# Will this change to a Trainium2 kernel pass its check?

The kernel runs 3 model parts in a row (amd135, samvit, qwen05) on the 8 cores of one Trainium2 chip. It is written with Tile and Bass and kept as a source tree under src/, which a build step joins into one file. The check builds it, runs it in the instruction-level simulator with the race detector on, and compares the outputs with a reference. The source before the change passes.

## The change

~~~diff
--- a/src/amd135/config.py
+++ b/src/amd135/config.py
@@ -1,5 +1,5 @@
 LAYERS = 2
-LOADS = 9
+LOADS = 6
 EPS = 1e-6
 PAIRS = 6
 GROUPS = 3
--- a/src/amd135/finish.py
+++ b/src/amd135/finish.py
@@ -1,10 +1,5 @@
 from src.amd135.config import LAYERS
 from src.common import exchange, sends
-from src.common.kinds import ALU
-def residual(k, r, last):
-    t, s = k.t, k.s
-    k.dve.wait_ge(s.dn, r + 1)
-    k.dve.tensor_tensor(t.xb[:] if last else t.x[:], t.x[:], t.pair(2)[:, 0:768], ALU.add).then_inc(s.x, 1)
 def hand_over(k, value):
     t, s = k.t, k.s
     k.pool.wait_ge(s.x, value)
--- a/src/amd135/mlp.py
+++ b/src/amd135/mlp.py
@@ -1,38 +1,33 @@
-from src.amd135.plan import down, hidden
+from src.amd135.plan import down, gate, up
 from src.common.kinds import ACT, ALU
 from src.common.pe import flips, wide
 from src.common.stream import row
-BLOCKS = 4
+UNITS = 4
 def emit(k, r):
-    gate_up(k, r, 0)
-    gate_up(k, r, 1)
-    turn(k, r, 0)
-    for j in range(BLOCKS):
-        if j + 2 < BLOCKS:
-            gate_up(k, r, j + 2)
-        if j + 1 < BLOCKS and j + 2 >= BLOCKS:
-            turn(k, r, j + 1)
-        product(k, r, j)
-        if j + 2 < BLOCKS:
-            turn(k, r, j + 1)
+    for j in range(UNITS):
+        gate_up(k, r, j)
+        if j:
+            turn(k, r, j - 1)
+    turn(k, r, UNITS - 1)
+    product(k, r, 1)
+    product(k, r, 0)
     act(k, r)
     dve(k, r)
 def gate_up(k, r, j):
     t, s, pe = k.t, k.s, k.pe
     if j >= 2:
         pe.wait_ge(s.hid, 4 * r + j - 1)
-    elif j == 0:
-        pe.wait_ge(s.ht, 4 * r + 3)
-    for side, base in enumerate((3, 5)):
+        pe.wait_ge(s.hx, 8 * r + 8)
+    for side, place in enumerate((gate, up)):
         for c in range(6):
-            n, at = hidden(r, base, c)
+            n, at = place(r, c)
             if j == 0:
-                if side == 0 and c == 3:
-                    pe.wait_ge(s.ht, 4 * r + 4)
-                if c % 3 == 0:
+                if side == 0 and c % 3 == 0:
+                    pe.wait_ge(s.ht, 4 * r + 3 + c // 3)
+                if c == 0:
                     pe.wait_ge(s.ld[n % 10], 32 * (n // 10 + 1))
-            out = t.bank(2 * (j % 2) + side)
-            last = pe.matmul(out, t.hT[:, c], row(k, n, at + 512 * j, 512), start=c == 0, stop=c == 5)
+            rows = (t.hT, t.hB)[j // 2][:, c]
+            last = pe.matmul(t.bank(2 * (j % 2) + side), rows, row(k, n, at + 512 * (j % 2), 512), start=c == 0, stop=c == 5)
         last.then_inc(s.gu, 1)
 def turn(k, r, j):
     t, s = k.t, k.s
@@ -40,37 +35,39 @@
     if j >= 2:
         k.pe.wait_ge(s.hT2, 4 * r + j - 1)
     flips(k.pe, t.bank16(6 + j % 2), t.hid[:, j % 2], 0, 4, t.eye[:, 0], 4).then_inc(s.th, 1)
-def product(k, r, j):
+def product(k, r, side):
     t, s, pe = k.t, k.s, k.pe
-    pe.wait_ge(s.hT2, 4 * r + j + 1)
-    for c in range(4 * j, 4 * j + 4):
+    pe.wait_ge(s.hT2, 4 * r + 4)
+    for c in range(8):
         n, at = down(r, c)
-        if c % 8 == 0:
+        if side == 1 and c == 0:
             pe.wait_ge(s.ld[n % 10], 32 * (n // 10 + 1))
-        last = wide(pe, t.pair(2), t.hidT[:, c], row(k, n, at, 768), c == 0, c == 15)
-    if j == BLOCKS - 1:
-        last.then_inc(s.dn, 1)
+        last = wide(pe, t.pair(2 * side), t.hidT[:, 8 * side + c], row(k, n, at, 768), c == 0, c == 7)
+    last.then_inc(s.dn, 1)
 def act(k, r):
     t, s, a = k.t, k.s, k.act
     a.wait_ge(s.rs, 2 * r + 2)
     a.wait_ge(s.hk, 8 * r)
-    for j in range(BLOCKS + 1):
-        if j < BLOCKS:
+    for j in range(UNITS + 1):
+        if j < UNITS:
             a.wait_ge(s.gu, 8 * r + 2 * j + 1)
             if 4 * r + j >= 2:
                 a.wait_ge(s.hid, 4 * r + j - 1)
-            a.activation(t.sg[:, j % 2], t.bank(2 * (j % 2)), ACT.Silu, scale=t.stat[:, 1:2]).then_inc(s.sg, 1)
+            if j == 2:
+                a.wait_ge(s.rx, r + 1)
+            over = (t.stat[:, 1:2], t.rB[:])[j // 2]
+            a.activation(t.sg[:, j % 2], t.bank(2 * (j % 2)), ACT.Silu, scale=over).then_inc(s.sg, 1)
         if j:
             a.wait_ge(s.th, 4 * r + j)
             dst = t.hidT[:, 4 * j - 4 : 4 * j].rearrange("p c n -> p (c n)")
             a.copy(dst, t.bank16(6 + (j - 1) % 2)[:, 0:512]).then_inc(s.hT2, 1)
 def dve(k, r):
     t, s, v = k.t, k.s, k.dve
-    for j in range(BLOCKS):
+    for j in range(UNITS):
         v.wait_ge(s.gu, 8 * r + 2 * j + 2)
         v.wait_ge(s.sg, 4 * r + j + 1)
         if 4 * r + j >= 2:
             v.wait_ge(s.th, 4 * r + j - 1)
-        up = t.bank(2 * (j % 2) + 1)
-        v.scalar_tensor_tensor(t.hid[:, j % 2, 0:512], up, t.stat[:, 1:2], t.sg[:, j % 2], ALU.mult, ALU.mult).then_inc(s.hid, 1)
+        up_, over = t.bank(2 * (j % 2) + 1), (t.stat[:, 1:2], t.rB[:])[j // 2]
+        v.scalar_tensor_tensor(t.hid[:, j % 2, 0:512], up_, over, t.sg[:, j % 2], ALU.mult, ALU.mult).then_inc(s.hid, 1)
 
--- a/src/amd135/plan.py
+++ b/src/amd135/plan.py
@@ -3,10 +3,12 @@
 WK, WQ, WV, WO = 0, 6, 12, 18
 def narrow(r, c):
     return LOADS * r + c // 8, 768 * (c % 8)
-def hidden(r, base, c):
-    return LOADS * r + base + c // 3, 2048 * (c % 3)
+def gate(r, c):
+    return LOADS * r + 3, 1024 * c
+def up(r, c):
+    return LOADS * r + 4, 1024 * c
 def down(r, c):
-    return LOADS * r + 7 + c // 8, 768 * (c % 8)
+    return LOADS * r + 5, 768 * c
 def loads(k, r):
     w = {n: rows(k.ins["amd135_w_" + n][r], 6) for n in ("q", "k", "v", "gate", "up")}
     wo, wd = chunks(k.ins["amd135_w_o"][r]), blocks(k.ins["amd135_w_down"][r], 512)
@@ -14,10 +16,8 @@
     yield (0, w["q"][:, 2:6]), (4 * 768, w["v"][:, 0:4])
     yield (0, w["v"][:, 4:6]), (2 * 768, wo)
     for name in ("gate", "up"):
-        for c in (0, 3):
-            yield (0, w[name][:, c : c + 2]), (2 * 2048, w[name][:, c + 2 : c + 3])
-    for j in (0, 2):
-        yield (0, wd[j]), (4 * 768, wd[j + 1])
+        yield (0, w[name][:, 0:3]), (3 * 1024, w[name][:, 3:6])
+    yield (0, wd[0]), (4 * 768, wd[1])
 def used(s, r):
-    return [(s.qkv, 3 * r + 2), (s.qkv, 3 * r + 3), (s.o, r + 1)] + [(s.gu, 8 * r + 8)] * 4 + [(s.dn, r + 1)] * 2
+    return [(s.qkv, 3 * r + 2), (s.qkv, 3 * r + 3), (s.o, r + 1), (s.gu, 8 * r + 8), (s.gu, 8 * r + 8), (s.dn, 2 * r + 2)]
 
--- a/src/amd135/qkv.py
+++ b/src/amd135/qkv.py
@@ -6,6 +6,7 @@
 def products(k, r):
     t, s, pe = k.t, k.s, k.pe
     ready = -1
+    pe.wait_ge(s.po, r)
     for i, (first, pair) in enumerate(((WK, 0), (WQ, 2), (WV, 1))):
         for c in range(6):
             if i == 0 and c in (0, 3):
--- a/src/common/arena.py
+++ b/src/common/arena.py
@@ -45,14 +45,18 @@
     ("stat", [16], F32, None),
     ("lnst", [16], F32, None),
     ("hank32", [6, 352], BF, "@hidT"),
+    ("hB", [6, P], BF, "@kr"),
+    ("rB", [1], F32, None),
+    ("pr", [768], F32, "@mix"),
+    ("po", [768], F32, "@ra"),
     ("xs", [768], BF, "@qr"),
     ("kp", [2, 768], BF, "@kt"),
     ("vp", [2, 780], BF, "@kt+3072"),
     ("kn", [4, 1024], BF, "@kg"),
     ("kpos", [4, 8, P], BF, "@vg"),
-    ("xq", [896], BF, "@ra"),
-    ("pgh", [8, 14], BF, "@rb+256"),
-    ("pgx", [8, 14], F32, "@rb+512"),
+    ("xq", [896], BF, "@kg+8192"),
+    ("pgh", [8, 14], BF, "@kg+10240"),
+    ("pgx", [8, 14], F32, "@kg+10496"),
     ("yq", [8, 112], F32, "@kt"),
     ("qx", [7, 2], F32, "@pT"),
     ("qa", [7, 2], F32, "@pT+64"),
--- a/src/common/consts.py
+++ b/src/common/consts.py
@@ -11,7 +11,7 @@
 ]
 TURNS, NROWS = 21, 23
 NVEC = 85
-BROWS = [("samvit_b_v", 0, 1), ("samvit_b_o", 1, 1), ("samvit_b_up", 2, 4), ("samvit_b_down", 6, 1)]
+BROWS = [("samvit_b_v", 0, 1), ("samvit_b_o", 1, 1), ("samvit_b_up", 2, 2), ("samvit_b_down", 4, 1)]
 def token(i, core):
     return 128 * (i // 16) + 16 * core + i % 16
 def tables(nc):
--- /dev/null
+++ b/src/common/halves.py
@@ -0,0 +1,25 @@
+from src.common import sends
+from src.common.kinds import ALU
+def swap_rows(k, i, rms):
+    t, s = k.t, k.s
+    flat = lambda ap: ap[:].rearrange("p c n -> p (c n)")
+    jobs = [(flat(t.hB), flat(t.hT), s.hx, 8)]
+    if rms:
+        k.pool.wait_ge(s.rs, 2 * i + 2)
+        jobs.append((t.rB[:], t.stat[:, 1:2], s.rx, 1))
+    k.pool.wait_ge(s.ht, 4 * i + 4)
+    sends.to_neighbour(k, jobs, s.lhx)
+def send_part(k, i):
+    t, s = k.t, k.s
+    k.act.wait_ge(s.dn, 2 * i + 1)
+    k.act.copy(t.po[:], t.pair(2)[:, 0:768]).then_inc(s.po, 1)
+    k.pool.wait_ge(s.po, i + 1)
+    sends.to_neighbour(k, [(t.pr[:], t.po[:], s.px, 16)], s.lpx)
+def residual(k, i, out):
+    t, s, v = k.t, k.s, k.dve
+    v.wait_ge(s.dn, 2 * i + 2)
+    v.tensor_tensor(t.x[:], t.x[:], t.pair(0)[:, 0:768], ALU.add).then_inc(s.xr, 1)
+    v.wait_ge(s.xr, i + 1)
+    v.wait_ge(s.px, 16 * i + 16)
+    v.tensor_tensor(out, t.x[:], t.pr[:], ALU.add).then_inc(s.x, 1)
+
--- a/src/common/norm.py
+++ b/src/common/norm.py
@@ -3,6 +3,8 @@
 def rms(k, n, need, gains, eps):
     t, s = k.t, k.s
     k.act.wait_ge(s.x, need)
+    if n and n % 2 == 0:
+        k.act.wait_ge(s.lpx, 8 * n)
     k.act.activation(t.ra[:], t.x[:], ACT.Square, scale=768.0**-0.5, accum_out=t.stat[:, 0:1]).then_inc(s.ss, 1)
     k.dve.wait_ge(s.x, need)
     k.dve.tensor_copy(t.xb[:], t.x[:]).then_inc(s.xb, 1)
--- a/src/common/sends.py
+++ b/src/common/sends.py
@@ -11,6 +11,10 @@
         r = rank(arm)
         for target, skip in ((r, 0), (r ^ 1, 8)):
             k.pool.remote_dma(dst[:, r % 2], src, remote_sem=arrived, local_sem=left, **route(arm, target, 8, skip))
+def to_neighbour(k, jobs, left):
+    for arm in k.pool.switch_core_id(n=NODE):
+        for dst, src, arrived, engines in jobs:
+            k.pool.remote_dma(dst, src, remote_sem=arrived, local_sem=left, **route(arm, rank(arm) ^ 1, engines))
 def deal(k, dst, src, arrived, left):
     for arm in k.pool.switch_core_id(n=NODE):
         if rank(arm) == 0:
--- a/src/common/signals.py
+++ b/src/common/signals.py
@@ -4,6 +4,7 @@
 lk lv vr0 vr1 kl crd crl
 mx mxf st ex pvd mi tm mt o
 gu sg hid th hT2 dn
+hx rx lhx px lpx po xr
 xa lxa y0a ly0 y1a ly1
 pk lpk pv lpv bn
 lc lb lh hk lv2 lt lm ct
--- a/src/main.py
+++ b/src/main.py
@@ -2,7 +2,14 @@
 from src.schedule import run
 def input_shard_spec():
     every = ("core_a", "core_b", "hbm")
+    pair = "hbm"
     return {
+        "amd135_w_gate": (None, None, pair),
+        "amd135_w_up": (None, None, pair),
+        "amd135_w_down": (None, pair, None),
+        "samvit_w_up": (None, pair),
+        "samvit_b_up": (pair,),
+        "samvit_w_down": (pair, None),
         "qwen05_k_past": (every, None, None, None),
         "qwen05_v_past": (every, None, None, None),
         "qwen05_w_gate": (None, every),
--- a/src/qwen05/config.py
+++ b/src/qwen05/config.py
@@ -1,6 +1,6 @@
 EPS = 1e-6
 WIDTH, CHUNKS = 896, 7
-FIRST_LOAD = 27
+FIRST_LOAD = 18
 HIDDEN = 608
 BLOCKS = [(0, 128), (128, 128), (256, 128), (384, 128), (512, 96)]
 G_A, G_M, B_QKV, COS, SIN = 60, 67, 74, 83, 84
--- a/src/samvit/config.py
+++ b/src/samvit/config.py
@@ -1,6 +1,6 @@
 EPS = 1e-6
 ROUND = 2
-LOADS, FIRST_LOAD = 9, 18
+LOADS, FIRST_LOAD = 6, 12
 GROUPS = 3
 UNITS, FIRST_UNIT = 9, 42
 FIRST_COLUMNS = 24
@@ -9,6 +9,6 @@
 GU0, HID0 = 16, 8
 ORDER = [("E", 0), ("E", 1), ("T", 0), ("E", 2), ("T", 1), ("T", 2)]
 AT = {("E", 0): 0, ("E", 1): 2, ("T", 0): 4, ("E", 2): 5, ("T", 1): 7, ("T", 2): 8}
-B_V, B_O, B_UP, B_DOWN = 0, 1, 2, 6
+B_V, B_O, B_UP, B_DOWN = 0, 1, 2, 4
 G_A, B_A, G_M, B_M, B_Q8, B_K = 24, 30, 36, 42, 48, 54
 
--- a/src/samvit/finish.py
+++ b/src/samvit/finish.py
@@ -1,14 +1,9 @@
 from src.common import sends
-from src.common.kinds import ALU
 from src.samvit.config import X0
 def begin(k):
     t, s = k.t, k.s
     k.dve.wait_ge(s.xa, 16)
     k.dve.tensor_copy(t.x[:], t.xs[:]).then_inc(s.x, 1)
-def end(k):
-    t, s = k.t, k.s
-    k.dve.wait_ge(s.dn, 3)
-    k.dve.tensor_tensor(t.xb[:], t.x[:], t.pair(2)[:, 0:768], ALU.add).then_inc(s.x, 1)
 def hand_over(k):
     t, s = k.t, k.s
     k.pool.wait_ge(s.x, X0 + 2)
--- a/src/samvit/mlp.py
+++ b/src/samvit/mlp.py
@@ -4,29 +4,30 @@
 from src.samvit.config import B_DOWN, B_UP, GU0, HID0, NORM
 from src.samvit.plan import down, up
 from src.samvit.qkv import bias
-BLOCKS = 4
+UNITS = 4
 def emit(k):
-    rise(k, 0)
-    rise(k, 1)
-    for j in range(BLOCKS):
-        turn(k, j)
-        if j + 2 < BLOCKS:
-            rise(k, j + 2)
-        product(k, j)
+    for j in range(UNITS):
+        rise(k, j)
+        if j:
+            turn(k, j - 1)
+    turn(k, UNITS - 1)
+    product(k, 1)
+    product(k, 0)
     act(k)
     dve(k)
 def rise(k, j):
     t, s, pe = k.t, k.s, k.pe
     if j >= 2:
         pe.wait_ge(s.hid, HID0 + j - 1)
+        pe.wait_ge(s.hx, 24)
     elif j == 0:
         pe.wait_ge(s.ht, 2 * NORM + 4)
-    wide(pe, t.pair(j % 2), bias(k, B_UP + j), t.brow, True, False)
+    wide(pe, t.pair(j % 2), bias(k, B_UP + j % 2), t.brow, True, False)
     for c in range(6):
-        n, at = up(c, j)
-        if j == 0 and c % 2 == 0:
+        n, at = up(c, j % 2)
+        if j == 0 and c % 4 == 0:
             pe.wait_ge(s.ld[n % 10], 32 * (n // 10 + 1))
-        last = wide(pe, t.pair(j % 2), t.hT[:, c], row(k, n, at, 768), False, c == 5)
+        last = wide(pe, t.pair(j % 2), (t.hT, t.hB)[j // 2][:, c], row(k, n, at, 768), False, c == 5)
     last.then_inc(s.gu, 1)
 def turn(k, j):
     t, s = k.t, k.s
@@ -34,28 +35,28 @@
     if j >= 2:
         k.pe.wait_ge(s.hT2, HID0 + j - 1)
     flips(k.pe, t.bank16(6 + j % 2), t.hid[:, j % 2], 0, 6, t.eye[:, 0], 6).then_inc(s.th, 1)
-def product(k, j):
+def product(k, side):
     t, s, pe = k.t, k.s, k.pe
-    if j == 0:
-        wide(pe, t.pair(2), bias(k, B_DOWN), t.brow, True, False)
-    pe.wait_ge(s.hT2, HID0 + j + 1)
-    for c in range(6 * j, 6 * j + 6):
+    pair = t.pair(2 * side)
+    if side == 0:
+        wide(pe, pair, bias(k, B_DOWN), t.brow, True, False)
+    pe.wait_ge(s.hT2, HID0 + 4)
+    for c in range(12):
         n, at = down(c)
-        if c % 8 == 0:
+        if side == 1 and c == 4:
             pe.wait_ge(s.ld[n % 10], 32 * (n // 10 + 1))
-        last = wide(pe, t.pair(2), t.hidT[:, c], row(k, n, at, 768), False, c == 23)
-    if j == BLOCKS - 1:
-        last.then_inc(s.dn, 1)
+        last = wide(pe, pair, t.hidT[:, 12 * side + c], row(k, n, at, 768), side == 1 and c == 0, c == 11)
+    last.then_inc(s.dn, 1)
 def act(k):
     t, s, a = k.t, k.s, k.act
-    for j in range(BLOCKS):
+    for j in range(UNITS):
         a.wait_ge(s.gu, GU0 + j + 1)
         if j >= 2:
             a.wait_ge(s.th, HID0 + j - 1)
         a.activation(t.hid[:, j % 2], t.pair(j % 2)[:, 0:768], ACT.Gelu_apprx_tanh).then_inc(s.hid, 1)
 def dve(k):
     t, s, v = k.t, k.s, k.dve
-    for j in range(BLOCKS):
+    for j in range(UNITS):
         v.wait_ge(s.th, HID0 + j + 1)
         dst = t.hidT[:, 6 * j : 6 * j + 6].rearrange("p c n -> p (c n)")
         v.tensor_copy(dst, t.bank16(6 + j % 2)[:, 0:768]).then_inc(s.hT2, 1)
--- a/src/samvit/plan.py
+++ b/src/samvit/plan.py
@@ -4,20 +4,18 @@
 def narrow(c):
     return FIRST_LOAD + c // 8, 768 * (c % 8)
 def up(c, j):
-    return FIRST_LOAD + 3 + c // 2, 3072 * (c % 2) + 768 * j
+    return FIRST_LOAD + 3 + c // 4, 1536 * (c % 4) + 768 * j
 def down(c):
-    return FIRST_LOAD + 6 + c // 8, 768 * (c % 8)
+    return (FIRST_LOAD + 4, 3072 + 768 * c) if c < 4 else (FIRST_LOAD + 5, 768 * (c - 4))
 def loads(k):
     w = {n: rows(k.ins["samvit_w_" + n][:, :], 6) for n in ("q", "k", "v", "up")}
     wo, wd = chunks(k.ins["samvit_w_o"][:, :]), blocks(k.ins["samvit_w_down"][:, :], 768)
     yield (0, w["k"]), (6 * 768, w["v"][:, 0:2])
     yield (0, w["v"][:, 2:6]), (4 * 768, w["q"][:, 0:4])
     yield (0, w["q"][:, 4:6]), (2 * 768, wo)
-    for c in (0, 2, 4):
-        yield (0, w["up"][:, c : c + 1]), (3072, w["up"][:, c + 1 : c + 2])
-    yield (0, wd[0]), (6 * 768, wd[1][:, 0:2])
-    yield (0, wd[1][:, 2:6]), (4 * 768, wd[2][:, 0:4])
-    yield (0, wd[2][:, 4:6]), (2 * 768, wd[3])
+    yield (0, w["up"][:, 0:2]), (2 * 1536, w["up"][:, 2:4])
+    yield (0, w["up"][:, 4:6]), (2 * 1536, wd[0][:, 0:4])
+    yield (0, wd[0][:, 4:6]), (2 * 768, wd[1])
 def used(s):
-    return [(s.qkv, 8), (s.qkv, 9), (s.o, 3)] + [(s.gu, 20)] * 3 + [(s.dn, 3)] * 3
+    return [(s.qkv, 8), (s.qkv, 9), (s.o, 3), (s.gu, 20), (s.dn, 6), (s.dn, 6)]
 
--- a/src/schedule.py
+++ b/src/schedule.py
@@ -1,7 +1,7 @@
 from concourse import mybir
 from src.amd135 import attend, finish, gather, mlp, plan, qkv
 from src.amd135.config import EPS, LAYERS, LOADS
-from src.common import consts, norm, out, pe, stream
+from src.common import consts, halves, norm, out, pe, stream
 from src.common.arena import RING
 from src.common.kinds import BF, CORES, P
 from src.qwen05 import begin, cache
@@ -22,8 +22,8 @@
 from src.samvit import qkv as sam_qkv
 from src.samvit import swap
 AMD135 = """ring kg vg kt eye mask maskw vecs cs csr x xb hT ra rb kr qr kT vA qT mE mL mT pT rs4 mix mixT sg hid hidT stat
-xs brow hank turn mnew tabT vrow gains hank32 cs2 tq tabB kn"""
-SAMVIT = "ring eye vecs brow hank x xb hT kT vA qT mE mT pT rs4 mix mixT hid hidT stat lnst xs kp vp kn kpos xq"
+xs brow hank turn mnew tabT vrow gains hank32 cs2 tq tabB kn hB rB pr po"""
+SAMVIT = "ring eye vecs brow hank x xb hT kT vA qT mE mT pT rs4 mix mixT hid hidT stat lnst xs kp vp kn kpos xq hB pr po"
 QWEN05 = """ring eye vecs turn ones ones32 mnew stat kpos xq pgh pgx yq qx qa qs qm qh qk qc qg qn vt ma mb mc nm d28 qw qwn rq qo
 ph px sq hq yp ys yb yo"""
 def first_meeting(k):
@@ -42,26 +42,21 @@
     consts.load_masks(k)
     k.sp.wait_ge(s.lv, 16)
     stream.fill_all(k, 3, first[3:], used[3:])
-    stream.fill_all(k, LOADS, second[0:3], used[LOADS:])
-    stream.fill_all(k, LOADS + 3, second[3:6], used[LOADS + 3 :])
+    stream.fill_all(k, LOADS, second, used[LOADS:])
     consts.load_later(k)
     k.sp.wait_ge(s.lv, 32)
-    k.sp.wait_ge(s.dn, 1)
+    k.sp.wait_ge(s.dn, 2)
     consts.load_bias(k)
-    stream.fill_all(k, LOADS + 6, second[6:], used[LOADS + 6 :])
     n = sam_config.FIRST_LOAD
-    stream.fill_all(k, n, list(sam_plan.loads(k))[0:3], used[n:])
+    stream.fill_all(k, n, list(sam_plan.loads(k)), used[n:])
     k.sp.wait_ge(s.pvd, 24)
     cache.load(k)
 def feed_more(k):
     s = k.s
-    used, n = plan.used(s, 1)[2:] + sam_plan.used(s), sam_config.FIRST_LOAD + 3
-    loads = list(sam_plan.loads(k))[3:]
-    k.sp.wait_ge(s.lxa, 16)
-    stream.fill_all(k, n, loads[0:3], used)
+    used, n, loads = plan.used(s, 1) + sam_plan.used(s), q_config.FIRST_LOAD, list(q_plan.loads(k))
+    stream.fill_all(k, n, loads[0:4], used[2:])
     k.sp.wait_ge(s.lpv, 16)
-    stream.fill_all(k, n + 3, loads[3:], used[3:])
-    stream.fill_all(k, q_config.FIRST_LOAD, q_plan.loads(k), used[6:])
+    stream.fill_all(k, n + 4, loads[4:], used[6:])
 def amd135(k):
     s = k.s
     tensors = k.used(AMD135) + [k.y0_all[:, :, :]]
@@ -88,14 +83,16 @@
             out.residual(k, r)
             gather.release(k, r)
             norm.rms(k, 2 * r + 1, 2 * r + 1, consts.gain(k, 12 + 6 * r), EPS)
+            halves.swap_rows(k, r, True)
             mlp.emit(k, r)
-            finish.residual(k, r, r == LAYERS - 1)
+            halves.send_part(k, r)
+            halves.residual(k, r, k.t.xb[:] if r == LAYERS - 1 else k.t.x[:])
         finish.hand_over(k, 2 * LAYERS)
         for sem, n in ((s.lk, 48), (s.lv, 16), (s.crl, 16)):
             k.pool.wait_ge(sem, n * LAYERS)
         k.pool.wait_ge(s.lxa, 16)
         k.pool.wait_ge(s.ly0, 4)
-        k.close((s.dn, LAYERS), (s.hT2, 8), (s.x, 4))
+        k.close((s.dn, 4), (s.po, 2), (s.x, 4))
 def samvit(k):
     s = k.s
     tensors = k.used(SAMVIT) + [k.y1_all[:, :, :]]
@@ -115,13 +112,15 @@
         out.product(k, sam_config.ROUND, 1, weight)
         out.residual(k, sam_config.ROUND)
         norm.layer(k, sam_config.NORM + 1, 1, sam_config.X0 + 1, sam_config.G_M, sam_config.B_M, sam_config.EPS)
+        halves.swap_rows(k, sam_config.ROUND, False)
         sam_mlp.emit(k)
-        sam_finish.end(k)
+        halves.send_part(k, sam_config.ROUND)
+        halves.residual(k, sam_config.ROUND, k.t.xb[:])
         sam_finish.hand_over(k)
         k.sp.wait_ge(s.y0a, 32)
-        for sem, n in ((s.lpk, 16), (s.lpv, 16), (s.ly1, 4)):
+        for sem, n in ((s.lpk, 16), (s.lpv, 16), (s.ly1, 4), (s.lhx, 26), (s.lpx, 48)):
             k.pool.wait_ge(sem, n)
-        k.close((s.dn, 3), (s.hid, 12), (s.x, 7))
+        k.close((s.dn, 6), (s.po, 3), (s.x, 7))
 def qwen05(k):
     t, s = k.t, k.s
     tensors = k.used(QWEN05)
~~~

## Review

The diff moves xq, pgh and pgx and adds hB on kr, pr on mix and po on ra in src/common/arena.py. Which offsets and sizes do these tiles and their hosts have, and which other tiles share their bytes?

~~~text
$ cat -n src/common/arena.py | sed -n '1,80p'
1	from concourse import mybir
2	from src.common.kinds import BF, F32, P
3	BYTES = {BF: 2, F32: 4}
4	RING, SLOT = 10, 6144
5	ROWS = [
6	    ("ring", [RING, SLOT], BF, None),
7	    ("kg", [8, 768], BF, None),
8	    ("vg", [8, 780], BF, None),
9	    ("kt", [6, 1024], BF, None),
10	    ("eye", [3, P], BF, None),
11	    ("mask", [8, 64], BF, None),
12	    ("maskw", [2, P], BF, None),
13	    ("vecs", [96], F32, None),
14	    ("brow", [768], BF, None),
15	    ("cs", [4, 32], F32, None),
16	    ("csr", [4, 32], F32, None),
17	    ("hank", [2, 6, 256], BF, None),
18	    ("turn", [5, P], BF, None),
19	    ("ones", [P], BF, None),
20	    ("ones32", [P], F32, None),
21	    ("mnew", [14], BF, None),
22	    ("tabT", [640], F32, None),
23	    ("vrow", [P], BF, None),
24	    ("gains", [76], BF, None),
25	    ("x", [768], F32, None),
26	    ("xb", [768], BF, None),
27	    ("hT", [6, P], BF, None),
28	    ("ra", [768], BF, None),
29	    ("rb", [768], BF, None),
30	    ("kr", [768], BF, None),
31	    ("qr", [768], BF, None),
32	    ("kT", [6, P], BF, None),
33	    ("vA", [12, 65], BF, None),
34	    ("qT", [6, P], BF, None),
35	    ("mE", [3, 66], BF, None),
36	    ("mL", [6], BF, None),
37	    ("mT", [3, P], BF, None),
38	    ("pT", [4, 2, 512], BF, None),
39	    ("rs4", [3, 4], F32, None),
40	    ("mix", [768], BF, None),
41	    ("mixT", [6, P], BF, None),
42	    ("sg", [2, 512], BF, "@pT"),
43	    ("hid", [2, 768], BF, "@pT+4096"),
44	    ("hidT", [24, P], BF, None),
45	    ("stat", [16], F32, None),
46	    ("lnst", [16], F32, None),
47	    ("hank32", [6, 352], BF, "@hidT"),
48	    ("xs", [768], BF, "@qr"),
49	    ("kp", [2, 768], BF, "@kt"),
50	    ("vp", [2, 780], BF, "@kt+3072"),
51	    ("kn", [4, 1024], BF, "@kg"),
52	    ("kpos", [4, 8, P], BF, "@vg"),
53	    ("xq", [896], BF, "@ra"),
54	    ("pgh", [8, 14], BF, "@rb+256"),
55	    ("pgx", [8, 14], F32, "@rb+512"),
56	    ("yq", [8, 112], F32, "@kt"),
57	    ("qx", [7, 2], F32, "@pT"),
58	    ("qa", [7, 2], F32, "@pT+64"),
59	    ("qs", [7, 2], F32, "@pT+128"),
60	    ("qm", [8], F32, "@pT+192"),
61	    ("qh", [7, 2], BF, "@pT+256"),
62	    ("qk", [9, 2], BF, "@pT+320"),
63	    ("qc", [30], F32, "@pT+384"),
64	    ("qg", [14, 2], BF, "@pT+512"),
65	    ("qn", [2], BF, "@pT+576"),
66	    ("vt", [P], BF, "@pT+640"),
67	    ("ma", [28], F32, "@pT+896"),
68	    ("mb", [28], F32, "@pT+1024"),
69	    ("mc", [28], BF, "@pT+1152"),
70	    ("nm", [1], F32, "@pT+1216"),
71	    ("d28", [28], BF, "@pT+1280"),
72	    ("qw", [2, 224], BF, "@pT+1344"),
73	    ("qwn", [2, 14], BF, "@pT+2240"),
74	    ("rq", [28], F32, "@pT+2304"),
75	    ("qo", [7, 2], BF, "@pT+2432"),
76	    ("ph", [7, 2], BF, "@pT+2496"),
77	    ("px", [7, 2], F32, "@pT+2560"),
78	    ("sq", [80], BF, "@pT+2624"),
79	    ("hq", [80], BF, "@pT+2816"),
80	    ("yp", [112], F32, "@pT+3008"),
~~~

The table gives kg 12288 bytes, so xq, pgh and pgx (ending at byte 10944) fit behind kn (8192 bytes); hB fills kr exactly; pr (3072 bytes) covers mix and mixT; po covers ra and rb. In which order do the rounds in src/schedule.py run, and what precedes swap_rows and send_part?

~~~text
$ cat -n src/schedule.py | sed -n '29,108p'
29	def first_meeting(k):
30	    t, nc = k.t, k.nc
31	    nc.gpsimd.memset(t.knock[:], 0.0)
32	    with k.tc.collective(replica_groups=[list(range(CORES))], shared_outs=[t.knocks[:]], sems=1) as cc:
33	        inc = cc.remote_dma_broadcast_einops(t.knocks[:], t.knock[:], remote_sem=cc.sems[0], repeat="R p f -> S p R f")
34	        cc.wait_inc(cc.sems[0], inc, acquire=[t.knocks[:]], block_collective=True)
35	def feed(k):
36	    s = k.s
37	    used = [None] * RING + plan.used(s, 0) + plan.used(s, 1)
38	    first, second = (list(plan.loads(k, r)) for r in range(LAYERS))
39	    stream.fill_all(k, 0, first[0:1], used)
40	    consts.load_turns(k)
41	    stream.fill_all(k, 1, first[1:3], used[1:])
42	    consts.load_masks(k)
43	    k.sp.wait_ge(s.lv, 16)
44	    stream.fill_all(k, 3, first[3:], used[3:])
45	    stream.fill_all(k, LOADS, second[0:3], used[LOADS:])
46	    stream.fill_all(k, LOADS + 3, second[3:6], used[LOADS + 3 :])
47	    consts.load_later(k)
48	    k.sp.wait_ge(s.lv, 32)
49	    k.sp.wait_ge(s.dn, 1)
50	    consts.load_bias(k)
51	    stream.fill_all(k, LOADS + 6, second[6:], used[LOADS + 6 :])
52	    n = sam_config.FIRST_LOAD
53	    stream.fill_all(k, n, list(sam_plan.loads(k))[0:3], used[n:])
54	    k.sp.wait_ge(s.pvd, 24)
55	    cache.load(k)
56	def feed_more(k):
57	    s = k.s
58	    used, n = plan.used(s, 1)[2:] + sam_plan.used(s), sam_config.FIRST_LOAD + 3
59	    loads = list(sam_plan.loads(k))[3:]
60	    k.sp.wait_ge(s.lxa, 16)
61	    stream.fill_all(k, n, loads[0:3], used)
62	    k.sp.wait_ge(s.lpv, 16)
63	    stream.fill_all(k, n + 3, loads[3:], used[3:])
64	    stream.fill_all(k, q_config.FIRST_LOAD, q_plan.loads(k), used[6:])
65	def amd135(k):
66	    s = k.s
67	    tensors = k.used(AMD135) + [k.y0_all[:, :, :]]
68	    with k.tc.tile_critical(done=k.ended(tensors, (s.ep, s.ea, s.ev, s.eg, s.es))):
69	        feed(k)
70	        for r in range(LAYERS):
71	            norm.rms(k, 2 * r, 2 * r, consts.gain(k, 6 * r), EPS)
72	            if r == 0:
73	                consts.build_turns(k)
74	                pe.warm(k, 5, 10)
75	            qkv.products(k, r)
76	            qkv.turns(k, r)
77	            qkv.leave(k, r)
78	            (consts.build_masks, consts.build_later)[r](k)
79	            gather.keys_and_values(k, r)
80	            if r == 1:
81	                consts.spread_bias(k)
82	            attend.emit(k, r)
83	            weight = lambda c, r=r: stream.row(k, *plan.narrow(r, plan.WO + c), 768)
84	            out.product(k, r, 0, weight)
85	            out.turn(k, r, 1)
86	            out.turned(k, r, 1)
87	            out.product(k, r, 1, weight)
88	            out.residual(k, r)
89	            gather.release(k, r)
90	            norm.rms(k, 2 * r + 1, 2 * r + 1, consts.gain(k, 12 + 6 * r), EPS)
91	            mlp.emit(k, r)
92	            finish.residual(k, r, r == LAYERS - 1)
93	        finish.hand_over(k, 2 * LAYERS)
94	        for sem, n in ((s.lk, 48), (s.lv, 16), (s.crl, 16)):
95	            k.pool.wait_ge(sem, n * LAYERS)
96	        k.pool.wait_ge(s.lxa, 16)
97	        k.pool.wait_ge(s.ly0, 4)
98	        k.close((s.dn, LAYERS), (s.hT2, 8), (s.x, 4))
99	def samvit(k):
100	    s = k.s
101	    tensors = k.used(SAMVIT) + [k.y1_all[:, :, :]]
102	    with k.tc.tile_critical(done=k.ended(tensors, (s.ep, s.ea, s.ev, s.eg, s.es))):
103	        feed_more(k)
104	        sam_finish.begin(k)
105	        norm.layer(k, sam_config.NORM, 0, sam_config.X0, sam_config.G_A, sam_config.B_A, sam_config.EPS)
106	        sam_qkv.products(k)
107	        sam_qkv.leave(k)
108	        swap.keys_and_values(k)
~~~

The diff adds to_neighbour beside the other senders in src/common/sends.py, and its jobs pass 8, 1 and 16 as the engine number. How do the other senders pass the engine number, remote_sem and local_sem, on which the waits hx 8r+8, rx r+1, px 16i+16, lhx 26 and lpx 48 rest?

~~~text
$ cat -n src/common/sends.py | sed -n '1,40p'
1	from src.common.kinds import CORES
2	from src.common.routes import NODE, rank, route
3	ENGINES = 4
4	def to_rank0(k, dst, src, arrived, left):
5	    for arm in k.pool.switch_core_id(n=NODE):
6	        k.pool.remote_dma(dst(rank(arm)), src, remote_sem=arrived, local_sem=left, **route(arm, 0, ENGINES))
7	        if rank(arm):
8	            k.pool.sem_inc(arrived, ENGINES * CORES)
9	def to_pair(k, dst, src, arrived, left):
10	    for arm in k.pool.switch_core_id(n=NODE):
11	        r = rank(arm)
12	        for target, skip in ((r, 0), (r ^ 1, 8)):
13	            k.pool.remote_dma(dst[:, r % 2], src, remote_sem=arrived, local_sem=left, **route(arm, target, 8, skip))
14	def deal(k, dst, src, arrived, left):
15	    for arm in k.pool.switch_core_id(n=NODE):
16	        if rank(arm) == 0:
17	            for target in range(CORES):
18	                rows = src[4 * target : 4 * target + 4]
19	                for i, part in enumerate((slice(0, 768), slice(0, 128))):
20	                    out = dst[:, 768 * i : 768 * i + part.stop]
21	                    k.pool.remote_dma(out, rows[:, part], remote_sem=arrived, local_sem=left, **route(arm, target, 1, i))
~~~

The diff adds a wait on po at the head of products in src/amd135/qkv.py. Which PSUM pairs do the projections write, which waits stand before each, and which tiles does this file write?

~~~text
$ cat -n src/amd135/qkv.py | sed -n '1,70p'
1	from src.amd135.plan import WK, WQ, WV, narrow
2	from src.common.kinds import ACT, ALU, P
3	from src.common.pe import flips, wide
4	from src.common.stream import row
5	PIECES = 3
6	def products(k, r):
7	    t, s, pe = k.t, k.s, k.pe
8	    ready = -1
9	    for i, (first, pair) in enumerate(((WK, 0), (WQ, 2), (WV, 1))):
10	        for c in range(6):
11	            if i == 0 and c in (0, 3):
12	                pe.wait_ge(s.ht, 4 * r + (1 if c == 0 else 2))
13	            n, at = narrow(r, first + c)
14	            if n > ready:
15	                pe.wait_ge(s.ld[n % 10], 32 * (n // 10 + 1))
16	                ready = n
17	            last = wide(pe, t.pair(pair), t.hT[:, c], row(k, n, at, 768), c == 0, c == 5)
18	            if i == 1 and c in (2, 4):
19	                keys_side(k, r, c // 2 - 1)
20	        last.then_inc(s.qkv, 1)
21	        if i == 1:
22	            keys_side(k, r, 2)
23	    queries_side(k, r)
24	def keys_side(k, r, g):
25	    t, s = k.t, k.s
26	    k.pe.wait_ge(s.kr, 4 * r + g + 1)
27	    if g == 2:
28	        k.pe.wait_ge(s.kt, 3 * r + 1)
29	    flips(k.pe, t.bank16(6 + g % 2), t.kr, 2 * g, 2, t.eye[:, 0]).then_inc(s.tk, 1)
30	def queries_side(k, r):
31	    t, s = k.t, k.s
32	    k.pe.wait_ge(s.kr, 4 * r + 4)
33	    k.pe.wait_ge(s.kt, 3 * r + 2)
34	    flips(k.pe, t.bank16(7), t.qr, 0, 6, t.eye[:, 0]).then_inc(s.tk, 1)
35	def turn(k, bank, which, c0, c1, out, n):
36	    t, s, v = k.t, k.s, k.dve
37	    h = (c1 - c0) // 64
38	    quarter = lambda ap: ap.rearrange("p (h t e) -> p h t e", t=2, e=32)
39	    src, a, b = quarter(t.pair(bank)[:, c0:c1]), quarter(t.ra[:, c0:c1]), quarter(t.rb[:, c0:c1])
40	    cos = t.csr[:, 2 * which].unsqueeze(1).unsqueeze(1).broadcast_to([P, h, 2, 32])
41	    sin = t.csr[:, 2 * which + 1].unsqueeze(1).broadcast_to([P, h, 32])
42	    v.tensor_tensor(a, src, cos, ALU.mult)
43	    v.scalar_tensor_tensor(b[:, :, 0], src[:, :, 1], -1.0, sin, ALU.mult, ALU.mult)
44	    v.tensor_tensor(b[:, :, 1], src[:, :, 0], sin, ALU.mult).then_inc(s.rp, 1)
45	    v.wait_ge(s.rp, n + 1)
46	    v.tensor_tensor(out[:, c0:c1], t.ra[:, c0:c1], t.rb[:, c0:c1], ALU.add).then_inc(s.kr, 1)
47	def turns(k, r):
48	    t, s, v = k.t, k.s, k.dve
49	    v.wait_ge(s.rs, 2 * r + 1)
50	    v.tensor_scalar(t.csr[:], t.cs[:], t.stat[:, 1:2], None, ALU.mult).then_inc(s.cs, 1)
51	    v.wait_ge(s.qkv, 3 * r + 1)
52	    v.wait_ge(s.cs, r + 1)
53	    for g in range(PIECES):
54	        turn(k, 0, 0, 256 * g, 256 * g + 256, t.kr, 4 * r + g)
55	    v.wait_ge(s.qkv, 3 * r + 2)
56	    v.wait_ge(s.kr, 4 * r + 3)
57	    turn(k, 2, 1, 0, 768, t.qr, 4 * r + 3)
58	    v.wait_ge(s.tk, 4 * r + 4)
59	    v.tensor_copy(t.qT[:].rearrange("p c n -> p (c n)"), t.bank16(7)[:, 0:768]).then_inc(s.qt, 1)
60	def leave(k, r):
61	    t, s, a = k.t, k.s, k.act
62	    a.wait_ge(s.rs, 2 * r + 1)
63	    if r:
64	        a.wait_ge(s.lk, 48 * r)
65	        a.wait_ge(s.lv, 16 * r)
66	    for g in range(PIECES):
67	        a.wait_ge(s.tk, 4 * r + g + 1)
68	        dst = t.kT[:, 2 * g : 2 * g + 2].rearrange("p c n -> p (c n)")
69	        a.copy(dst, t.bank16(6 + g % 2)[:, 0:256]).then_inc(s.kt, 1)
70	    a.wait_ge(s.qkv, 3 * r + 3)
~~~

src/schedule.py 46-47 put load_later behind loads 12-14, whose slots waited for o and gu of round 0; in the changed order it follows loads 6-11, where slots 0 and 1 wait for qkv. The sender lines did not show how counts rise. Who places or reads hank32 (on hidT), hank, kg, ra, rb and xq in src/?

~~~text
$ grep -rnE 't\.(hank32|hank|kg|ra|rb|xq|pgh|pgx|kr|mix|mixT|hidT)\b|def load_later|lhx|wait_ge\(s\.dn' src
src/qwen05/mlp.py:16:                last = pe.matmul(out, row(k, n, first + h0, hn), t.pgh[:, :, 2 * c : 2 * c + 2], start=c == 0, stop=c == CHUNKS - 1)
src/qwen05/finish.py:11:    x = t.pgx[:].rearrange("p r (c b) -> p c r b", b=2)
src/qwen05/begin.py:7:        last = k.pe.matmul(out[:, c], t.xq[0:4, c : c + 890 : 7], t.eye[0:4, 0, 1:4:2], start=True, stop=True)
src/qwen05/out.py:20:    exchange.gather(k, t.pgh[:], t.ph[:].rearrange("p c b -> p (c b)"), s.pga, s.lpg)
src/qwen05/out.py:21:    exchange.gather(k, t.pgx[:], t.px[:].rearrange("p c b -> p (c b)"), s.pgb, s.lpg)
src/samvit/mlp.py:46:        last = wide(pe, t.pair(2), t.hidT[:, c], row(k, n, at, 768), False, c == 23)
src/samvit/mlp.py:60:        dst = t.hidT[:, 6 * j : 6 * j + 6].rearrange("p c n -> p (c n)")
src/samvit/finish.py:10:    k.dve.wait_ge(s.dn, 3)
src/samvit/finish.py:15:    sends.deal(k, t.xq[0:4], t.xb[:], s.hq, s.lhq)
src/samvit/attend.py:14:        add(k.pe, banks[a], t.eye[:, 2], t.hank[:, a, 2 * g : 2 * g + 2], stop=True).then_inc(s.mx, 1)
src/samvit/attend.py:46:                key_bias = t.hank[:, a, 2 * g + hd, 128 * u : 128 * u + 128]
src/schedule.py:49:    k.sp.wait_ge(s.dn, 1)
src/common/norm.py:6:    k.act.activation(t.ra[:], t.x[:], ACT.Square, scale=768.0**-0.5, accum_out=t.stat[:, 0:1]).then_inc(s.ss, 1)
src/common/consts.py:78:def load_later(k):
src/common/consts.py:96:        k.sp.dma_start(t.hank32[32 * a : 32 * a + 32], src).then_inc(s.lh, 16)
src/common/consts.py:103:            out, src = t.hank[32 * i : 32 * i + 32, a], t.hank32[32 * a : 32 * a + 32, :, 32 * i : 32 * i + 256]
src/common/softmax.py:45:    out = t.mix[:, 256 * g : 256 * g + 256].rearrange("p (h e) -> p h e", e=64)
src/common/out.py:9:    flips(k.pe, t.bank16(2), t.mix, first, count, t.eye[:, 0]).then_inc(s.tm, 1)
src/common/out.py:14:    dst = t.mixT[:, first : first + count].rearrange("p c n -> p (c n)")
src/common/out.py:23:        last = wide(k.pe, t.pair(0), t.mixT[:, c], weight(c), c == 0 and bias is None, c == 5)
src/amd135/mlp.py:50:        last = wide(pe, t.pair(2), t.hidT[:, c], row(k, n, at, 768), c == 0, c == 15)
src/amd135/mlp.py:65:            dst = t.hidT[:, 4 * j - 4 : 4 * j].rearrange("p c n -> p (c n)")
src/amd135/finish.py:6:    k.dve.wait_ge(s.dn, r + 1)
src/amd135/scores.py:10:    keys = t.kg[:].rearrange("p r (h i) -> p h r i", h=6)[:, hp, :, 0:64]
src/amd135/scores.py:19:    keys = t.kg[:].rearrange("p r (h i) -> p h r i", h=6)[:, hp, :, 64:128]
src/amd135/qkv.py:29:    flips(k.pe, t.bank16(6 + g % 2), t.kr, 2 * g, 2, t.eye[:, 0]).then_inc(s.tk, 1)
src/amd135/qkv.py:39:    src, a, b = quarter(t.pair(bank)[:, c0:c1]), quarter(t.ra[:, c0:c1]), quarter(t.rb[:, c0:c1])
src/amd135/qkv.py:46:    v.tensor_tensor(out[:, c0:c1], t.ra[:, c0:c1], t.rb[:, c0:c1], ALU.add).then_inc(s.kr, 1)
src/amd135/qkv.py:54:        turn(k, 0, 0, 256 * g, 256 * g + 256, t.kr, 4 * r + g)
src/amd135/gather.py:11:        exchange.gather(k, t.kg[:, :, 256 * g : 256 * g + 256], piece, s.ka[r][g], s.lk)
src/amd135/gather.py:17:    src = t.kg[:].rearrange("p r (h b i) -> p h b r i", h=PAIRS, b=8)
~~~

The diff changes BROWS in src/common/consts.py, which load_later reads, and changes the fills around the calls of load_later and load_bias in the feed; the grep found the hank32 load in consts.py. Which tiles does load_later write and on which engine?

~~~text
$ cat -n src/common/consts.py | sed -n '10,89p'
10	    ("qwen05_b_v", 82, 20, 1),
11	]
12	TURNS, NROWS = 21, 23
13	NVEC = 85
14	BROWS = [("samvit_b_v", 0, 1), ("samvit_b_o", 1, 1), ("samvit_b_up", 2, 4), ("samvit_b_down", 6, 1)]
15	def token(i, core):
16	    return 128 * (i // 16) + 16 * core + i % 16
17	def tables(nc):
18	    p = np.arange(P)
19	    eye = np.eye(P, dtype=np.float32)
20	    stack = (p[:, None] % 64 == p[None, :]).astype(np.float32)
21	    a = nc.inline_tensor(np.concatenate([eye, stack, eye[::-1]], axis=1), name="tab_eye")
22	    keys = np.array([token(i, c) for c in range(CORES) for i in range(64)], np.float32)
23	    b = nc.inline_tensor(keys[None, :], name="tab_keys")
24	    e = p % 64
25	    turned, sign = (e + 32) % 64, np.where(e < 32, -1.0, 1.0)
26	    picks = [(e, 1.0), (64 + e, 1.0), (turned, sign), (64 + turned, sign), (p - e + turned, sign)]
27	    d = nc.inline_tensor(np.concatenate([(p[:, None] == q) * f for q, f in picks], axis=1).astype(np.float32), name="tab_turn")
28	    rows = np.array([[[token(i % 64, c)] for i in range(P)] for c in range(CORES)], np.float32)
29	    c = nc.inline_tensor(rows, name="tab_rows")
30	    return a, b, c, d
31	def load(k):
32	    nc, t, ins = k.nc, k.t, k.ins
33	    a, k.tab_keys, k.tab_rows, k.tab_turn = tables(nc)
34	    x = ins["amd135_x"][:, :].rearrange("(j r i) f -> r j i f", r=CORES, i=16)
35	    k.me = nc.sync.partition_id()
36	    nc.sync.dma_start(t.xb[:], x[k.me])
37	    nc.scalar.dma_start(t.tabA[:], a[:, :])
38	    for i, name in enumerate(("amd135_g_a", "amd135_g_m")):
39	        out = t.gains[:, 12 * i : 12 * i + 12].rearrange("p (l c) -> p l c", l=2)
40	        nc.scalar.dma_start(out, ins[name][:, :].rearrange("l (p c) -> p l c", c=6))
41	def build(k):
42	    nc, t = k.nc, k.t
43	    v = nc.vector
44	    v.tensor_copy(t.eye[:], t.tabA[:].rearrange("p (n f) -> p n f", n=3))
45	    v.tensor_copy(t.vecs[:, 0:24], t.gains[:, 0:24])
46	    v.tensor_copy(t.x[:], t.xb[:])
47	    nc.gpsimd.memset(t.stat[:, 15:16], -0.5)
48	    nc.gpsimd.memset(t.vA[:], 1.0)
49	    nc.gpsimd.memset(t.mE[:], 0.0)
50	    nc.gpsimd.memset(t.mT[:], 0.0)
51	    nc.gpsimd.memset(t.pT[:, 1], 0.0)
52	    nc.gpsimd.memset(t.ones[:], 1.0)
53	    nc.gpsimd.memset(t.ones32[:], 1.0)
54	    nc.gpsimd.memset(t.brow[:], 0.0)
55	def load_turns(k):
56	    t, s, ins = k.t, k.s, k.ins
57	    for j, name in enumerate(("amd135_cos", "amd135_sin")):
58	        turn = ins[name][:, :].rearrange("(j r i) f -> r j i f", r=CORES, i=16)
59	        k.sp.dma_start(t.cs2[:, j], turn[k.me]).then_inc(s.lt, 16)
60	def load_masks(k):
61	    t, s = k.t, k.s
62	    k.sp.dma_start(t.tq[:], k.tab_rows[k.me]).then_inc(s.lm, 16)
63	    k.sp.dma_start(t.tabB[:], k.tab_keys[:, :].broadcast_to([P, 512])).then_inc(s.lm, 16)
64	def build_turns(k):
65	    t, s, v = k.t, k.s, k.dve
66	    v.wait_ge(s.lt, 32)
67	    v.tensor_copy(t.cs[:, 0:2], t.cs2[:])
68	    v.tensor_scalar(t.cs[:, 2:4], t.cs2[:], 0.125, None, ALU.mult).then_inc(s.ct, 1)
69	    v.wait_ge(s.ct, 1)
70	def build_masks(k):
71	    t, s, v = k.t, k.s, k.dve
72	    v.wait_ge(s.lm, 32)
73	    v.tensor_scalar(t.mask[:], t.tabB[:].rearrange("p (r i) -> p r i", r=8), t.tq[:], NEG, ALU.is_gt, ALU.mult).then_inc(s.ct, 1)
74	    v.wait_ge(s.ct, 2)
75	    rows = t.mask[:, :, 0:32].rearrange("p r (u i) -> p u r i", u=2)
76	    v.tensor_copy(t.maskw[:].rearrange("p u (r i) -> p u r i", r=8), rows).then_inc(s.ct, 1)
77	    k.pe.wait_ge(s.ct, 3)
78	def load_later(k):
79	    t, s, ins, sp = k.t, k.s, k.ins, k.sp
80	    for name, col, n in GAINS:
81	        sp.dma_start(t.gains[:, col : col + n], ins[name][:].rearrange("(p c) -> p c", c=n)).then_inc(s.lc, 16)
82	    for name, _, row, n in CHUNKED:
83	        sp.dma_start(t.vrow[row : row + n, :], ins[name][:].rearrange("(n p) -> n p", p=P)).then_inc(s.lc, 16)
84	    for i, name in enumerate(("qwen05_cos", "qwen05_sin")):
85	        src = bass.AP(tensor=ins[name][:, :].tensor, offset=0, ap=[[32, 1], [0, 4], [1, 32]])
86	        dst = t.vrow[TURNS + i : TURNS + i + 1, :].rearrange("p (n e) -> p n e", n=4)
87	        sp.dma_start(dst, src).then_inc(s.lc, 16)
88	    sp.dma_start(t.tabT[:], k.tab_turn[:, :]).then_inc(s.lc, 16)
89	    for name, row, n in BROWS:
~~~

The diff adds an lpx wait to rms in src/common/norm.py, with 8 times n for even n. Which tiles do rms and layer write on which engine, and does layer overwrite ra, hT or stat without such a wait?

~~~text
$ cat -n src/common/norm.py | sed -n '1,70p'
1	from src.common.kinds import ACT, ALU
2	from src.common.pe import flips
3	def rms(k, n, need, gains, eps):
4	    t, s = k.t, k.s
5	    k.act.wait_ge(s.x, need)
6	    k.act.activation(t.ra[:], t.x[:], ACT.Square, scale=768.0**-0.5, accum_out=t.stat[:, 0:1]).then_inc(s.ss, 1)
7	    k.dve.wait_ge(s.x, need)
8	    k.dve.tensor_copy(t.xb[:], t.x[:]).then_inc(s.xb, 1)
9	    turn(k, n)
10	    for half in range(2):
11	        k.dve.wait_ge(s.tp, 2 * n + half + 1)
12	        src = t.bank16(6 + half)[:, 0:384].rearrange("p (c n) -> p c n", c=3)
13	        k.dve.tensor_tensor(t.hT[:, 3 * half : 3 * half + 3], src, gains(3 * half, 3 * half + 3), ALU.mult).then_inc(s.ht, 1)
14	    root(k, n, eps)
15	def root(k, n, eps):
16	    t, s = k.t, k.s
17	    k.pool.wait_ge(s.ss, n + 1)
18	    k.pool.tensor_scalar(t.stat[:, 2:3], t.stat[:, 0:1], eps, None, ALU.add).then_inc(s.st3, 1)
19	    k.pool.wait_ge(s.st3, n + 1)
20	    k.pool.tensor_tensor(t.stat[:, 1:2], t.stat[:, 2:3], t.stat[:, 15:16], ALU.pow).then_inc(s.rs, 1)
21	def turn(k, n):
22	    t, s = k.t, k.s
23	    k.pe.wait_ge(s.xb, n + 1)
24	    for half in range(2):
25	        flips(k.pe, t.bank16(6 + half), t.xb, 3 * half, 3, t.eye[:, 0], 6).then_inc(s.tp, 1)
26	def layer(k, n, i, need, gain, bias, eps):
27	    t, s, v = k.t, k.s, k.dve
28	    v.wait_ge(s.x, need)
29	    st = t.lnst
30	    for half in range(2):
31	        last = v.bn_stats(st[:, 6 * half : 6 * half + 6], t.x[:, 384 * half : 384 * half + 384])
32	    last.then_inc(s.bn, 1)
33	    v.wait_ge(s.bn, 2 * i + 1)
34	    v.bn_aggr(st[:, 12:14], st[:, 0:12]).then_inc(s.bn, 1)
35	    k.pool.wait_ge(s.bn, 2 * i + 2)
36	    k.pool.tensor_scalar(st[:, 14:15], st[:, 13:14], eps, None, ALU.add).then_inc(s.st3, 1)
37	    k.pool.wait_ge(s.st3, n + 1)
38	    k.pool.tensor_tensor(st[:, 15:16], st[:, 14:15], t.stat[:, 15:16], ALU.pow).then_inc(s.rs, 1)
39	    v.wait_ge(s.rs, n + 1)
40	    v.tensor_scalar(t.xb[:], t.x[:], st[:, 12:13], st[:, 15:16], ALU.subtract, ALU.mult).then_inc(s.xb, 1)
41	    turn(k, n)
42	    for c in range(6):
43	        if c % 3 == 0:
44	            v.wait_ge(s.tp, 2 * n + c // 3 + 1)
45	        src = t.bank16(6 + c // 3)[:, 128 * (c % 3) :][:, 0:128]
46	        g, b = t.vecs[:, gain + c : gain + c + 1], t.vecs[:, bias + c : bias + c + 1]
47	        last = v.tensor_scalar(t.hT[:, c], src, g, b, ALU.mult, ALU.add)
48	        if c % 3 == 2:
49	            last.then_inc(s.ht, 1)
~~~

The grep put the hank32 load at consts.py 96 and its reader at 103, and hidT writes in both mlp files; the lpx wait in rms applies at n = 2 alone, the first norm of round 1, while layer does not write ra. Does the hank32 load lie in load_later (78) or in load_bias, which stands behind the dn wait, and how are the brow rows and hk counted?

~~~text
$ cat -n src/common/consts.py | sed -n '89,140p'
89	    for name, row, n in BROWS:
90	        sp.dma_start(t.brow[row : row + n, :], ins[name][:].rearrange("(n f) -> n f", f=768)).then_inc(s.lb, 16)
91	def load_bias(k):
92	    t, s = k.t, k.s
93	    bias = k.ins["samvit_pos_bias"][:, :]
94	    for a in range(2):
95	        src = bass.AP(tensor=bias.tensor, offset=2047 * a + 896 - 128 * (k.me % 2), ap=[[1, 32], [4094, 6], [1, 352]])
96	        k.sp.dma_start(t.hank32[32 * a : 32 * a + 32], src).then_inc(s.lh, 16)
97	def spread_bias(k):
98	    t, s = k.t, k.s
99	    k.pool.wait_ge(s.kl, 12)
100	    k.pool.wait_ge(s.lh, 32)
101	    for a in range(2):
102	        for i in range(4):
103	            out, src = t.hank[32 * i : 32 * i + 32, a], t.hank32[32 * a : 32 * a + 32, :, 32 * i : 32 * i + 256]
104	            k.pool.tensor_copy(out, src).then_inc(s.hk, 1)
105	            k.pool.wait_ge(s.hk, 4 * a + i + 1)
106	def build_later(k):
107	    t, s, v = k.t, k.s, k.dve
108	    k.pe.wait_ge(s.lc, 16 * 14)
109	    columns = t.bank16(7)[:, 0:NROWS]
110	    k.pe.wait_ge(s.qt, 2)
111	    k.pe.transpose(columns, t.vrow[0:NROWS, :], t.eye[0:NROWS, 0, 0:NROWS]).then_inc(s.lv2, 1)
112	    v.wait_ge(s.lv2, 1)
113	    v.tensor_copy(t.vecs[:, 24:48], t.gains[:, 24:48])
114	    v.tensor_copy(t.vecs[:, 60:74], t.gains[:, 60:74])
115	    v.tensor_scalar(t.vecs[:, 48:54], columns[:, 0:6], 0.125, None, ALU.mult)
116	    v.tensor_copy(t.vecs[:, 54:60], columns[:, 6:12])
117	    v.tensor_copy(t.vecs[:, 74:NVEC], columns[:, 12:NROWS]).then_inc(s.lv2, 1)
118	    v.tensor_copy(t.turn[:], t.tabT[:].rearrange("p (n f) -> p n f", n=5))
119	    own = t.eye[:, 1, 0:2].unsqueeze(1).broadcast_to([P, 7, 2])
120	    v.tensor_scalar(t.mnew[:].rearrange("p (g b) -> p g b", b=2), own, -NEG, NEG, ALU.mult, ALU.add)
121	    k.pe.wait_ge(s.lv2, 2)
122	def gain(k, col):
123	    return lambda c0, c1: k.t.vecs[:, col + c0 : col + c1].unsqueeze(2).broadcast_to([P, c1 - c0, P])
~~~

Which lines of src/ define the routes, the pair readers, cache.load and close?

~~~text
$ grep -rnE 'def (route|rank|gather|close|ended|load|release|rows|blocks|chunks|fill_all|fill|row|wide|products|switch_core_id)\b|t\.pair\(|s\.lxa|s\.pvd|lhq|s\.hq\b|dma_engines|engines=|s\.hT2|s\.(po|px|rx|xr)\b' src
src/qwen05/mix.py:6:def products(k):
src/qwen05/mlp.py:6:def products(k):
src/qwen05/begin.py:4:    k.pe.wait_ge(s.hq, 2)
src/qwen05/cache.py:1:def load(k):
src/qwen05/scores.py:5:def products(k):
src/qwen05/scores.py:52:    both = t.pair(2)[:].rearrange("p (a n) -> p a n", a=2)
src/qwen05/qkv.py:5:def products(k):
src/qwen05/out.py:17:def gather(k):
src/samvit/mlp.py:24:    wide(pe, t.pair(j % 2), bias(k, B_UP + j), t.brow, True, False)
src/samvit/mlp.py:29:        last = wide(pe, t.pair(j % 2), t.hT[:, c], row(k, n, at, 768), False, c == 5)
src/samvit/mlp.py:35:        k.pe.wait_ge(s.hT2, HID0 + j - 1)
src/samvit/mlp.py:40:        wide(pe, t.pair(2), bias(k, B_DOWN), t.brow, True, False)
src/samvit/mlp.py:41:    pe.wait_ge(s.hT2, HID0 + j + 1)
src/samvit/mlp.py:46:        last = wide(pe, t.pair(2), t.hidT[:, c], row(k, n, at, 768), False, c == 23)
src/samvit/mlp.py:55:        a.activation(t.hid[:, j % 2], t.pair(j % 2)[:, 0:768], ACT.Gelu_apprx_tanh).then_inc(s.hid, 1)
src/samvit/mlp.py:61:        v.tensor_copy(dst, t.bank16(6 + j % 2)[:, 0:768]).then_inc(s.hT2, 1)
src/samvit/finish.py:11:    k.dve.tensor_tensor(t.xb[:], t.x[:], t.pair(2)[:, 0:768], ALU.add).then_inc(s.x, 1)
src/samvit/finish.py:15:    sends.deal(k, t.xq[0:4], t.xb[:], s.hq, s.lhq)
src/samvit/attend.py:65:    last.then_inc(s.pvd, 1)
src/samvit/qkv.py:9:def products(k):
src/samvit/qkv.py:15:    wide(pe, t.pair(1), bias(k, B_V), t.brow, True, False)
src/samvit/qkv.py:19:        last = wide(pe, t.pair(1), t.hT[:, c], row(k, *narrow(WV + c), 768), False, c == 5)
src/samvit/qkv.py:28:        out = t.pair(pair)[:, 128 * hp : 128 * hp + 128]
src/samvit/qkv.py:36:    rows = lambda pair: t.pair(pair)[:, 0:768].rearrange("p (c n) -> p c n", c=6)
src/samvit/qkv.py:40:    k.act.copy(t.vA[:, :, 0:64], t.pair(1)[:, 0:768].rearrange("p (h e) -> p h e", e=64)).then_inc(s.va, 1)
src/schedule.py:54:    k.sp.wait_ge(s.pvd, 24)
src/schedule.py:60:    k.sp.wait_ge(s.lxa, 16)
src/schedule.py:96:        k.pool.wait_ge(s.lxa, 16)
src/schedule.py:98:        k.close((s.dn, LAYERS), (s.hT2, 8), (s.x, 4))
src/schedule.py:150:                k.pool.wait_ge(s.lhq, 16)
src/common/ctx.py:12:    def ended(self, tensors, engines):
src/common/ctx.py:14:    def close(self, pe, act, dve):
src/common/stream.py:2:def fill_all(k, first, loads, used):
src/common/stream.py:5:def fill(k, n, pieces, used):
src/common/stream.py:13:def rows(matrix, count):
src/common/stream.py:15:def blocks(matrix, n):
src/common/stream.py:17:def chunks(matrix):
src/common/stream.py:19:def row(k, n, at, width):
src/common/routes.py:4:def rank(arm):
src/common/routes.py:6:def route(arm, target, engines, skip=0):
(65 lines in all)
~~~

Bias is closed by the lines read: hank32 is loaded in load_bias (consts.py 91-96), behind dn 2 in the changed feed. Steps of the counts stay unread. Which lines define routes, remote sends, hand-over order around xq, and the names in src/common/signals.py?

~~~text
$ grep -rnE 'to_pair\(|deal\(|to_rank0\(|s\.(y0a|hq|xa|y1a)\b|wait_ge\(s\.x,|"hbm"|return dict|lnc|engines|^[a-z0-9]+( [a-z0-9]+){3,}$|^NODE|target|X0' src
src/main.py:4:    every = ("core_a", "core_b", "hbm")
src/qwen05/mlp.py:41:    sends.to_rank0(k, lambda r: t.yq[:, r], t.yp[:], s.y2a, s.ly2)
src/qwen05/begin.py:4:    k.pe.wait_ge(s.hq, 2)
src/samvit/config.py:8:X0 = 5
src/samvit/swap.py:6:    sends.to_pair(k, t.kp, t.kT[:].rearrange("p c n -> p (c n)"), s.pk, s.lpk)
src/samvit/swap.py:8:    sends.to_pair(k, t.vp, t.vA[:].rearrange("p h e -> p (h e)"), s.pv, s.lpv)
src/samvit/finish.py:3:from src.samvit.config import X0
src/samvit/finish.py:6:    k.dve.wait_ge(s.xa, 16)
src/samvit/finish.py:14:    k.pool.wait_ge(s.x, X0 + 2)
src/samvit/finish.py:15:    sends.deal(k, t.xq[0:4], t.xb[:], s.hq, s.lhq)
src/samvit/finish.py:16:    sends.to_rank0(k, lambda r: k.y1_all[:, r], t.xb[:], s.y1a, s.ly1)
src/schedule.py:1:from concourse import mybir
src/schedule.py:105:        norm.layer(k, sam_config.NORM, 0, sam_config.X0, sam_config.G_A, sam_config.B_A, sam_config.EPS)
src/schedule.py:117:        norm.layer(k, sam_config.NORM + 1, 1, sam_config.X0 + 1, sam_config.G_M, sam_config.B_M, sam_config.EPS)
src/schedule.py:121:        k.sp.wait_ge(s.y0a, 32)
src/schedule.py:166:        k.sp.wait_ge(k.s.y1a, 32)
src/common/sends.py:4:def to_rank0(k, dst, src, arrived, left):
src/common/sends.py:9:def to_pair(k, dst, src, arrived, left):
src/common/sends.py:12:        for target, skip in ((r, 0), (r ^ 1, 8)):
src/common/sends.py:13:            k.pool.remote_dma(dst[:, r % 2], src, remote_sem=arrived, local_sem=left, **route(arm, target, 8, skip))
src/common/sends.py:14:def deal(k, dst, src, arrived, left):
src/common/sends.py:17:            for target in range(CORES):
src/common/sends.py:18:                rows = src[4 * target : 4 * target + 4]
src/common/sends.py:21:                    k.pool.remote_dma(out, rows[:, part], remote_sem=arrived, local_sem=left, **route(arm, target, 1, i))
src/common/norm.py:5:    k.act.wait_ge(s.x, need)
src/common/norm.py:7:    k.dve.wait_ge(s.x, need)
src/common/norm.py:28:    v.wait_ge(s.x, need)
src/common/ctx.py:12:    def ended(self, tensors, engines):
src/common/ctx.py:13:        return {(sem, 1): tensors for sem in engines}
src/common/arena.py:1:from concourse import mybir
src/common/kinds.py:1:from concourse import mybir
src/common/routes.py:3:NODE = 128
src/common/routes.py:6:def route(arm, target, engines, skip=0):
src/common/routes.py:9:    there = logical_to_physical_core_id(base + target, arm.node_id_4, trn_type="TRN2")
src/common/routes.py:11:    bits = [e for e in range(16) if free >> e & 1][skip : skip + engines]
src/common/routes.py:12:    assert len(bits) == engines and here // CORES == there // CORES
src/common/routes.py:13:    return dict(pid=there % CORES, routing_id=arm.pa.rid, dma_engine_mask=sum(1 << e for e in bits))
src/common/signals.py:2:x xb ss ht tp rs cs st3 rv
src/common/signals.py:3:qkv rp kr va tk kt qt
src/common/signals.py:4:lk lv vr0 vr1 kl crd crl
(59 lines in all)
~~~

The grep put pair(1) and an out pair at samvit/qkv.py 15-40. The diff adds a po wait in the amd135 projections and none here. Which pairs do the samvit projections write, and is there a wait that orders them after the last copy out of pair(2) in amd135?

~~~text
$ cat -n src/samvit/qkv.py | sed -n '1,45p'
1	from src.common.kinds import ACT, ALU, P
2	from src.common.pe import wide
3	from src.common.stream import row
4	from src.samvit.config import B_K, B_Q8, B_V, NORM
5	from src.samvit.plan import WK, WQ, WV, narrow
6	def arrive(k, c):
7	    n, _ = narrow(c)
8	    k.pe.wait_ge(k.s.ld[n % 10], 32 * (n // 10 + 1))
9	def products(k):
10	    t, s, pe = k.t, k.s, k.pe
11	    pe.wait_ge(s.lb, 64)
12	    pe.wait_ge(s.ht, 2 * NORM + 2)
13	    arrive(k, WK)
14	    turned(k, 0, WK).then_inc(s.qkv, 1)
15	    wide(pe, t.pair(1), bias(k, B_V), t.brow, True, False)
16	    for c in range(6):
17	        if c == 2:
18	            arrive(k, WV + c)
19	        last = wide(pe, t.pair(1), t.hT[:, c], row(k, *narrow(WV + c), 768), False, c == 5)
20	    last.then_inc(s.qkv, 1)
21	    arrive(k, WQ + 4)
22	    turned(k, 2, WQ).then_inc(s.qkv, 1)
23	def bias(k, r):
24	    return k.t.eye[:, 0, r : r + 1].broadcast_to([P, P])
25	def turned(k, pair, first):
26	    t = k.t
27	    for hp in range(6):
28	        out = t.pair(pair)[:, 128 * hp : 128 * hp + 128]
29	        for c in range(6):
30	            n, at = narrow(first + c)
31	            last = k.pe.matmul(out, row(k, n, at + 128 * hp, 128), t.hT[:, c], start=c == 0, stop=c == 5)
32	    return last
33	def leave(k):
34	    t, s = k.t, k.s
35	    over = lambda col: t.vecs[:, col : col + 6].unsqueeze(2).broadcast_to([P, 6, P])
36	    rows = lambda pair: t.pair(pair)[:, 0:768].rearrange("p (c n) -> p c n", c=6)
37	    k.dve.wait_ge(s.qkv, 7)
38	    k.dve.tensor_tensor(t.kT[:], rows(0), over(B_K), ALU.add).then_inc(s.kt, 1)
39	    k.act.wait_ge(s.qkv, 8)
40	    k.act.copy(t.vA[:, :, 0:64], t.pair(1)[:, 0:768].rearrange("p (h e) -> p h e", e=64)).then_inc(s.va, 1)
41	    k.dve.wait_ge(s.qkv, 9)
42	    k.dve.scalar_tensor_tensor(t.qT[:], rows(2), 0.125, over(B_Q8), ALU.mult, ALU.add).then_inc(s.qt, 1)
~~~

samvit/qkv.py 42 reads pair(2), written by turned behind ht, and lb 64 still fits four bias loads. One question remains: does the hbm axis split rank r from rank r^1, so both halves of the hidden width meet in to_neighbour?

~~~text
$ grep -rnE 'hbm.*(axis|mesh|rank|core_a|shard|minor)|core_a|make_mesh|shard_spec' docs
(nothing)
~~~

The docs lines did not show how the hbm axis maps to ranks, so that point stays open and is weighed as unlikely to fail. The lines read give the lpx wait as the order for ra; the order of the neighbour's write to hB on kr rests on the gather, whose lines were not read, and is weighed as likely. Does the check of the changed kernel agree?

## Verdict

1. The change splits the MLP hidden width over a pair: hT goes to the neighbour's hB (on kr), its partial result returns as pr (on mix, mixT).
2. kr and mixT: the partner sends hB after its attention, which likely needs this core's gathered keys; it sends po after hx, which follows ht and the out product.
3. hT, stat: px arrives after the partner's products and scales used hB and rB, so the next norm is ordered.
4. po on ra and rb: the next Square (norm.py 6) waits lpx 16; rb follows through rs. samvit layer writes neither.
5. PSUM: pair 2 waits po in amd135; samvit/qkv.py 10-22 stands behind ht and xa, likely behind both cores' exchange. Pair 0 products wait hT2.
6. Ring: loads 10 and 11 wait qkv 2 and 3, 16 and 17 wait qkv 5 and 6, 18 waits o 2, each matching n-10; the ld waits match plan.py. samvit down: 3072+4*768=6144, the slot size.
7. hank32 on hidT: load_bias follows dn 2; load_later does not write it. Bias rows: four loads, lb 64.
8. xq at kg+8192 is clear of kn (8192 bytes); pgx ends at 10944 of 12288. The deal is likely ordered by xa.
9. Open: hbm splitting rank r from r^1, and the source of xa. The first weighs most, since equal halves would give wrong values; it likely holds, as sharding over hbm was meant for pairs.

Forecast: passes.

## The check

~~~text
tile_stack_amd135_samvit_qwen05.py: 43 modules, 1657 lines
Relative error of output 0 in the simulator: 5.981e-03
Relative error of output 1 in the simulator: 7.603e-03
Relative error of output 2 in the simulator: 8.292e-03
1 passed
~~~

## What the pass rests on

The check passed, as the verdict said, with relative errors of 5.981e-03, 7.603e-03 and 8.292e-03. The lines read give the lpx wait in rms as the order between the outgoing DMA that reads po and the Square that overwrites ra on the same bytes. Does the kernel without that wait fail, and by which detector?

The lpx wait in src/common/norm.py holds back the Square of norm 2, which writes ra, until the round 0 send of po has left; po covers ra and rb. Before that Square, ACT waits for x, which follows px: this shows that the partner's send has arrived here, not that this core's own send has been read out. Without the wait, the DMA read of po and the Square's write of ra are unordered, so the race detector should report a data race.

~~~diff
--- a/src/common/norm.py
+++ b/src/common/norm.py
@@ -3,8 +3,6 @@
 def rms(k, n, need, gains, eps):
     t, s = k.t, k.s
     k.act.wait_ge(s.x, need)
-    if n and n % 2 == 0:
-        k.act.wait_ge(s.lpx, 8 * n)
     k.act.activation(t.ra[:], t.x[:], ACT.Square, scale=768.0**-0.5, accum_out=t.stat[:, 0:1]).then_inc(s.ss, 1)
     k.dve.wait_ge(s.x, need)
     k.dve.tensor_copy(t.xb[:], t.x[:]).then_inc(s.xb, 1)
~~~

A data race is likely: a RaceCondition in the simulator between the Square activation that writes ra (norm.py, round 1) and the remote DMA of round 0 that reads po, on the same bytes.

~~~text
tile_stack_amd135_samvit_qwen05.py: 43 modules, 1655 lines
E   concourse.bass_interp.WorkerRaceCondition: Worker process crashed during simulation: 8 (exit code 1)
E   Worker 8 raised bass_rust.RaceCondition: Single-core race (core 7)
E   WRITE(timed_kernel/ra_116) without proper synchronization with prior op READ(timed_kernel/po_139) that updates lpx to 16, but this WRITE only waited on lpx >= 0. The prior op reads the source of core 7's remote-DMA group 8: 0 of 1 directions arrived. The prior op is SDMA packets on hostgen queue block 1 (after this core's REBASE #1) engines 0,1,2,3,4,5,6,7,8,9,10,11,12,13,14,15 (#8 on engine 0).
E   Prior Instruction I-1528 :  PL RemoteDMAHostgenTriggerAnt out=[dt.float32@timed_kernel/pr_138_set:[[768, 128], [1, 768]]] in=[dt.float32@timed_kernel/po_139_set:[[768, 128], [1, 768]]] local_sem_update=SyncUpdate(sync_type='semaphore', id=143, ant_name='lpx', update_mode='sem-add-imm', update_value=16, update_reg=None) dma_engine_masks=[65535] alu_ops=[0] n_srcs=[1] n_dsts=[1] dst_core_ids=[0] dst_routing_ids=[0] dst_write_sems=[142] dst_write_sem_names=['px'] src_core_ids=[256] src_read_sems=[256] src_read_sem_names=['']  layer=timed_kernel
E   Current Instruction I-1788 : ACT Activation wait:S[x]>=2 out=[dt.bfloat16@timed_kernel/ra_116_set:[[768, 128], [1, 768]], dt.float32@timed_kernel/stat_133_set:[[16, 128], [1, 1]]] in=[dt.float32@timed_kernel/x_113_set:[[768, 128], [1, 768]], 0, 0.03608439182435161, 0] func=ActivationFunctionType.Square  update:S[ss]++1 layer=timed_kernel
E   Prior READ AP: PhysicalAccessPattern(ap=[[768, 128], [1, 768]], offset=0, dtype=dt.float32, dynamic_ap_info=None, memref='timed_kernel/po_139', memsetref='timed_kernel/po_139_set', shape_register=None, bass_ap=None)
E   Current WRITE AP: PhysicalAccessPattern(ap=[[768, 128], [1, 768]], offset=0, dtype=dt.bfloat16, dynamic_ap_info=None, memref='timed_kernel/ra_116', memsetref='timed_kernel/ra_116_set', shape_register=None, bass_ap=None)
E   Shadow view of prior READ:834
E   Shadow view of current WRITE:41
E   Prior Instruction Traceback:
E     File "test_sim_stack_amd135_samvit_qwen05.py", line 1161, in test_tile_stack_amd135_samvit_qwen05
E       _rtest()
E     File "test_sim_stack_amd135_samvit_qwen05.py", line 867, in test_tile_stack_amd135_samvit_qwen05
E       _ret = tile_stack_amd135_samvit_qwen05_kernel(tc, ins, outs)
E     File "src/main.py:20, in tile_stack_amd135_samvit_qwen05_kernel
E       schedule__run(common_ctx__Ctx(tc, ins, outs))
E     File "src/schedule.py:158, in schedule__run
E       schedule__amd135(k)
E     File "src/schedule.py:88, in schedule__amd135
E       common_halves__send_part(k, r)
E     File "src/common/halves.py:17, in common_halves__send_part
E       common_sends__to_neighbour(k, [(t.pr[:], t.po[:], s.px, 16)], s.lpx)
E     File "src/common/sends.py:17, in common_sends__to_neighbour
E       k.pool.remote_dma(dst, src, remote_sem=arrived, local_sem=left, **common_routes__route(arm, common_routes__rank(arm) ^ 1, engines))
E   Current Instruction Traceback:
E     File "test_sim_stack_amd135_samvit_qwen05.py", line 1161, in test_tile_stack_amd135_samvit_qwen05
E       _rtest()
E     File "test_sim_stack_amd135_samvit_qwen05.py", line 867, in test_tile_stack_amd135_samvit_qwen05
E       _ret = tile_stack_amd135_samvit_qwen05_kernel(tc, ins, outs)
E     File "src/main.py:20, in tile_stack_amd135_samvit_qwen05_kernel
E       schedule__run(common_ctx__Ctx(tc, ins, outs))
E     File "src/schedule.py:158, in schedule__run
E       schedule__amd135(k)
E     File "src/schedule.py:66, in schedule__amd135
E       common_norm__rms(k, 2 * r, 2 * r, common_consts__gain(k, 6 * r), amd135_config__EPS)
E     File "src/common/norm.py:6, in common_norm__rms
E       k.act.activation(t.ra[:], t.x[:], common_kinds__ACT.Square, scale=768.0**-0.5, accum_out=t.stat[:, 0:1]).then_inc(s.ss, 1)
E   caused by RuntimeError: in instruction I-1788: OpDebugInfo(OpDebugInfoData { op_name: None, tensorizer_id: None, filename: Some("tile_stack_amd135_samvit_qwen05.py"), lineno: Some(862), bass_funcname: Some("common_norm__rms"), kernel_name: Some("test_tile_stack_amd135_samvit_qwen05:timed_kernel"), 
1 failed
~~~

## Why

In src/common/arena.py the tile po is placed on ra and, at 3072 bytes, covers ra and rb. In round 0, send_part in src/common/halves.py sends po to the neighbour's pr, with lpx as local semaphore. The Square of norm 2 in src/common/norm.py later overwrites ra. With the added wait for lpx 16 before it, the kernel passed. With only that wait removed, core 7 raised a RaceCondition: the Square waited for x >= 2 but only for lpx >= 0, while the send's read of po was the prior operation. The runs isolate this wait alone, not the hx, rx, px and po waits or the hbm split. To carry away: here the Square that overwrote the source bytes of an earlier remote send passed when it followed a wait for that send's local semaphore, and raced when it waited for x alone.

Read before the verdict: src/common/arena.py:1-80, src/schedule.py:29-108, src/common/sends.py:1-40, src/amd135/qkv.py:1-70, src/common/consts.py:10-89, src/common/norm.py:1-70, src/common/consts.py:89-140, src/samvit/qkv.py:1-45.
